# Will this change to a Trainium2 kernel pass its check?

The kernel runs 3 model parts in a row (aimv2, helium, llama1b) on the 8 cores of one Trainium2 chip. It is written with Tile and Bass and kept as a source tree under src/, which a build step joins into one file. The check builds it, runs it in the instruction-level simulator with the race detector on, and compares the outputs with a reference. The source before the change passes.

## The change

~~~diff
--- a/src/aimv2/stages.py
+++ b/src/aimv2/stages.py
@@ -8,6 +8,7 @@
 from src.llama1b import cache
 from src.llama1b import loads as l_loads
 def attention(K):
+    exchange.probe(K.X, K.A["dbg"][:, :], K.A["l_rp"][:, 0:128])
     with K.section("aimv2_attention") as (nc, A, L, W, R):
         nc.scalar.preload_act_table_set(norms.TABLES)
         loads.first(nc, A, W, K.ins, K.table)
@@ -22,7 +23,7 @@
         front.run(nc, A, L, W, R)
     K.X.move(K.A["a_mixS"][:, :, :], K.A["a_mixT"][:, :], rearrange="R e (S t) -> S e R t", sizes=dict(R=8, S=8, t=64))
 def output(K):
-    exchange.probe(K.X, K.A["dbg"][:, :], K.A["ones"][:, :])
+    exchange.probe(K.X, K.A["dbg2"][:, :], K.A["l_rp"][:, 0:128])
     with K.section("helium_twice") as (nc, A, L, W, R):
         angles.twice(nc, A, L, W)
     K.warm(8)
@@ -86,6 +87,7 @@
                dve="a_y0 a_rs0 a_x1")
     K.X.move(K.A["a_uT0"][:, :, :, :], K.A["a_u0"][:, :, :], repeat="R p k t -> S p R k t")
 def close(K):
+    exchange.probe(K.X, K.A["dbg3"][:, :], K.A["l_rp"][:, 0:128])
     with K.section("aimv2_close") as (nc, A, L, W, R):
         for p in range(2):
             s = closing.reduce(nc, A, L, R, 1, p)
--- a/src/common/consts.py
+++ b/src/common/consts.py
@@ -8,7 +8,7 @@
     AT[_n] = (_at, _at + _w)
     _at += _w
 TOTAL = _at
-TENSORS = [("consts", (128, TOTAL), BF), ("ones", (128, 128), BF), ("eps", (128, 2), F32), ("dbg", (8, 128), BF)]
+TENSORS = [("consts", (128, TOTAL), BF), ("ones", (128, 128), BF), ("eps", (128, 2), F32), ("dbg", (8, 128), BF), ("dbg2", (8, 128), BF), ("dbg3", (8, 128), BF)]
 def table():
     c = np.zeros((128, TOTAL), np.float32)
     r = np.arange(128)
--- a/src/common/kit.py
+++ b/src/common/kit.py
@@ -16,7 +16,7 @@
     def exchanges(self):
         ordered = {E.PE, E.Activation, E.DVE, E.Pool}
         self.nc.gpsimd.memset(self.A["l_rp"][:, :], 0.0)
-        with self.tc.manual_schedule(engines=ordered), exchange.opened(self.tc, [self.A[n][:] for n in RECEIVED] + [self.A['dbg'][:]], 40) as self.X:
+        with self.tc.manual_schedule(engines=ordered), exchange.opened(self.tc, [self.A[n][:] for n in RECEIVED] + [self.A[n][:] for n in ('dbg', 'dbg2', 'dbg3')], 60) as self.X:
             yield
     def warm(self, count):
         with self.section("warm") as (nc, A, L, W, R):
~~~

## Review

The change adds two probe exchanges, moves the probe source from ones to l_rp and raises the number passed to exchange.opened from 40 to 60. Which lines of src/ name probe, opened, dbg or l_rp?

~~~text
$ grep -rnE 'probe|opened\(|dbg|l_rp|RECEIVED' src
src/aimv2/stages.py:25:    exchange.probe(K.X, K.A["dbg"][:, :], K.A["ones"][:, :])
src/common/kit.py:4:RECEIVED = ("a_mixS", "a_hmT0", "a_hmT1", "a_rp00", "a_rp01", "a_rp10", "a_rp11", "a_uT0", "a_uT1", "a_y0A", "h_x20", "h_x21", "h_scoutA", "h_x3A",
src/common/kit.py:5:            "h_mixA0", "h_mixA1", "h_mixA2", "h_y1A0", "h_y1A1", "h_y1A2", "l_rp")
src/common/kit.py:18:        self.nc.gpsimd.memset(self.A["l_rp"][:, :], 0.0)
src/common/kit.py:19:        with self.tc.manual_schedule(engines=ordered), exchange.opened(self.tc, [self.A[n][:] for n in RECEIVED] + [self.A['dbg'][:]], 40) as self.X:
src/common/consts.py:11:TENSORS = [("consts", (128, TOTAL), BF), ("ones", (128, 128), BF), ("eps", (128, 2), F32), ("dbg", (8, 128), BF)]
src/common/exchange.py:26:def probe(X, dst, src):
src/common/exchange.py:39:def opened(tc, outs, count):
src/llama1b/stages.py:46:    K.X.to_first(K.A["l_rp"][:, :], lambda r: [(K.A["l_rp"][16 * r:16 * r + 16, :], K.A["l_yp"][:, :])])
src/llama1b/config.py:13:    ("l_dg", (64, 64), BF), ("l_M", (128, 2, 16), BF), ("l_yp", (16, 2048), BF), ("l_rp", (128, 2048), BF), ("l_y2", (16, 2048), BF),
src/llama1b/output.py:31:        c = L.pe.up(nc.tensor.matmul(out, consts.get(A, "lane"), A["l_rp"][:, cols], start=False, stop=True))
src/llama1b/output.py:35:    L.pe.last(A["l_rp"], A["consts"])
~~~

The grep placed probe and opened in src/common/exchange.py at lines 26 and 39, and showed that l_rp is also in RECEIVED, is set by memset in kit.py line 18, is the target of to_first in src/llama1b/stages.py line 46 and is read in output.py line 31. What do probe and opened do with semaphores, queues and the number 60?

~~~text
$ cat -n src/common/exchange.py | sed -n '1,80p'
1	from contextlib import contextmanager
2	from concourse.mybir import EngineType as E
3	from concourse.replica_groups import get_cc_xor_peer_info
4	GROUPS = [list(range(8))]
5	NODE = 128
6	class Exchange:
7	    def __init__(self, tc, handle):
8	        self.tc, self.handle, self.used = tc, handle, 0
9	    def slot(self):
10	        self.used += 1
11	        return self.handle.sems[self.used - 1]
12	    def move(self, out, src, **pattern):
13	        sem = self.slot()
14	        inc = self.handle.remote_dma_broadcast_einops(out, src, remote_sem=sem, **pattern)
15	        self.handle.wait_inc(sem, inc, acquire=[out])
16	    def to_first(self, out, pairs):
17	        sem, total = self.slot(), sum(bin(peer(r, r).peer_dma_mask).count("1") * len(pairs(r)) for r in range(8))
18	        for arm in self.tc.SwitchCoreId([E.Pool], n=NODE):
19	            rank = arm.logical % 8
20	            to = peer(arm.logical, rank)
21	            for dst, src in pairs(rank):
22	                self.handle.remote_dma(dst, src, remote_sem=sem, pid=to.peer_pid, routing_id=to.peer_routing_id,
23	                                       dma_engine_mask=to.peer_dma_mask)
24	            if rank == 0:
25	                self.handle.wait_inc(sem, total, acquire=[out])
26	def probe(X, dst, src):
27	    slots = [X.slot() for _ in range(8)]
28	    for arm in X.tc.SwitchCoreId([E.Pool], n=NODE):
29	        rank = arm.logical % 8
30	        to = peer(arm.logical, rank)
31	        X.handle.remote_dma(dst[rank:rank + 1, :], src[0:1, :], remote_sem=slots[rank], pid=to.peer_pid, routing_id=to.peer_routing_id,
32	                            dma_engine_mask=to.peer_dma_mask)
33	        if rank == 0:
34	            for r in range(8):
35	                X.handle.wait_inc(slots[r], bin(peer(r, r).peer_dma_mask).count("1"), acquire=[dst], block_collective=True)
36	def peer(core, distance):
37	    return get_cc_xor_peer_info(core, distance)
38	@contextmanager
39	def opened(tc, outs, count):
40	    with tc.collective(replica_groups=GROUPS, shared_outs=outs, sems=count) as handle:
41	        yield Exchange(tc, handle)
~~~

Each probe takes 8 slots, sends one row from every core to dst rows on rank 0 and lets rank 0 wait on Pool with block_collective; slot() indexes handle.sems without reuse. What order of memset and collective does kit.py set?

~~~text
$ cat -n src/common/kit.py | sed -n '1,70p'
1	from contextlib import contextmanager
2	from concourse.mybir import EngineType as E
3	from src.common import arena, consts, exchange, lanes, pe, ring, stream
4	RECEIVED = ("a_mixS", "a_hmT0", "a_hmT1", "a_rp00", "a_rp01", "a_rp10", "a_rp11", "a_uT0", "a_uT1", "a_y0A", "h_x20", "h_x21", "h_scoutA", "h_x3A",
5	            "h_mixA0", "h_mixA1", "h_mixA2", "h_y1A0", "h_y1A1", "h_y1A2", "l_rp")
6	class Kit:
7	    def __init__(self, tc, ins, tables):
8	        self.tc, self.nc, self.ins = tc, tc.nc, ins
9	        self.A = arena.Arena(self.nc)
10	        self.A.plan(*tables)
11	        self.table = self.nc.inline_tensor(consts.table(), "consts")
12	        self.L = lanes.Lanes(tc, 12)
13	        self.W, self.R = stream.Stream(self.nc, self.A, self.L), ring.Ring(self.A, range(7))
14	        self.X, self.pid = None, None
15	    @contextmanager
16	    def exchanges(self):
17	        ordered = {E.PE, E.Activation, E.DVE, E.Pool}
18	        self.nc.gpsimd.memset(self.A["l_rp"][:, :], 0.0)
19	        with self.tc.manual_schedule(engines=ordered), exchange.opened(self.tc, [self.A[n][:] for n in RECEIVED] + [self.A['dbg'][:]], 40) as self.X:
20	            yield
21	    def warm(self, count):
22	        with self.section("warm") as (nc, A, L, W, R):
23	            pe.warm(nc, A, L, count)
24	    @contextmanager
25	    def section(self, name):
26	        with self.L.section(name):
27	            self.W.open()
28	            self.R.open()
29	            self.A.ready.clear()
30	            yield self.nc, self.A, self.L, self.W, self.R
~~~

The probes would take 24 slots in all. How many move and to_first sites does src/ hold, so that the slots can be counted against 60?

~~~text
$ grep -rnE '\.move\(|to_first\(|\.slot\(|exchanges\(|stages\.|def (attention|output|close)\(' src
src/aimv2/stages.py:10:def attention(K):
src/aimv2/stages.py:23:    K.X.move(K.A["a_mixS"][:, :, :], K.A["a_mixT"][:, :], rearrange="R e (S t) -> S e R t", sizes=dict(R=8, S=8, t=64))
src/aimv2/stages.py:24:def output(K):
src/aimv2/stages.py:44:        K.X.move(K.A[f"a_hmT{h}"][:, :, :, :], K.A[f"a_hm{h}"][:, :, :], repeat="R p k t -> S p R k t")
src/aimv2/stages.py:52:    K.X.move(K.A[f"a_rp{h}{p}"][:, :, :, :], K.A[f"a_yp{h}{p}"][:, :, :, :].rearrange("p s k t -> p (s k t)"),
src/aimv2/stages.py:87:    K.X.move(K.A["a_uT0"][:, :, :, :], K.A["a_u0"][:, :, :], repeat="R p k t -> S p R k t")
src/aimv2/stages.py:88:def close(K):
src/aimv2/stages.py:97:    K.X.move(K.A["a_uT1"][:, :, :, :], K.A["a_u1"][:, :, :], repeat="R p k t -> S p R k t")
src/aimv2/stages.py:103:        K.X.move(K.A["h_x20"][:, 0, :], K.A["a_rows0"][16:32, :, :].rearrange("t c n -> t (c n)"), rearrange="R t (S n) -> S (R t) n",
src/aimv2/stages.py:106:        K.X.move(K.A["h_x21"][:, :, :], K.A["a_rows1"][:, :, :].rearrange("t c n -> t (c n)"),
src/aimv2/stages.py:110:    K.X.to_first(y0[:, 2 * h:2 * h + 2, :], lambda r: [(y0[16 * r:16 * r + 16, 2 * h + i, :], rows[16 * i:16 * i + 16, 0, :]) for i in range(2)])
src/aimv2/loads.py:14:def output(nc, A, W, ins, cs):
src/schedule.py:10:    with K.exchanges():
src/common/kit.py:16:    def exchanges(self):
src/common/exchange.py:13:        sem = self.slot()
src/common/exchange.py:16:    def to_first(self, out, pairs):
src/common/exchange.py:17:        sem, total = self.slot(), sum(bin(peer(r, r).peer_dma_mask).count("1") * len(pairs(r)) for r in range(8))
src/common/exchange.py:27:    slots = [X.slot() for _ in range(8)]
src/llama1b/stages.py:43:def output(K):
src/llama1b/stages.py:46:    K.X.to_first(K.A["l_rp"][:, :], lambda r: [(K.A["l_rp"][16 * r:16 * r + 16, :], K.A["l_yp"][:, :])])
src/llama1b/loads.py:16:def output(nc, A, W, ins):
src/helium/stages.py:24:        K.X.move(K.A["h_scoutA"][:, :, :, :], K.A["h_scout"][:, :, :], repeat="R p h t -> S p R h t")
src/helium/stages.py:28:    K.X.move(K.A[f"h_mixA{i}"][:, :, :, :], K.A[f"h_mix{i}"][:, :, :], repeat="R p h t -> S p R h t")
src/helium/stages.py:34:    K.X.move(K.A["h_x3A"][:, :, :, :], K.A["h_x3"][:, :, :], repeat="R p n t -> S p R n t")
src/helium/stages.py:35:def output(K, i):
src/helium/stages.py:39:    K.X.to_first(y1[:, :, :], lambda r: [(y1[:, r, :], K.A[f"h_y1{i}"][:, :])])
src/helium/loads.py:13:def output(nc, A, W, ins):
~~~

The grep lists the move and to_first sites in aimv2, helium and llama1b stages and one use of exchanges in src/schedule.py line 10; loops are not yet counted. In what order, and how often, does schedule.py run the stages?

~~~text
$ cat -n src/schedule.py | sed -n '1,60p'
1	from src.aimv2 import config as a_config
2	from src.aimv2 import stages as aimv2
3	from src.common import consts, kit
4	from src.helium import config as h_config
5	from src.helium import stages as helium
6	from src.llama1b import config as l_config
7	from src.llama1b import stages as llama
8	def run(tc, ins, outs):
9	    K = kit.Kit(tc, ins, (consts.TENSORS, a_config.TENSORS, h_config.TENSORS, l_config.TENSORS))
10	    with K.exchanges():
11	        aimv2.attention(K)
12	        llama.constants(K)
13	        aimv2.output(K)
14	        aimv2.first_up(K)
15	        aimv2.down(K, 0, 0)
16	        aimv2.down(K, 0, 1)
17	        aimv2.second_up(K)
18	        aimv2.down(K, 1, 0)
19	        aimv2.down(K, 1, 1)
20	        helium.project(K, 0)
21	        helium.turn(K, 0)
22	        aimv2.close(K)
23	        helium.weights(K, 0)
24	        llama.keys(K, range(0, 4))
25	        aimv2.rows(K, 0)
26	        helium.mix(K, 0)
27	        llama.merge(K)
28	        llama.keys(K, range(4, 8))
29	        aimv2.rows(K, 1)
30	        helium.scout(K)
31	        helium.send(K, 0)
32	        helium.project(K, 1)
33	        llama.gain(K)
34	        helium.turn(K, 1)
35	        aimv2.result(K, 0)
36	        aimv2.result(K, 1)
37	        llama.project(K)
38	        helium.weights(K, 1)
39	        helium.weights(K, 2)
40	        llama.weights(K)
41	        helium.mix(K, 1)
42	        llama.values(K)
43	        llama.mix(K)
44	        helium.mix(K, 2)
45	        llama.output(K)
46	        for i in range(3):
47	            helium.output(K, i)
48	        llama.total(K)
49	        results(K, outs)
50	def results(K, outs):
51	    nc, A = K.nc, K.A
52	    with K.tc.If(K.pid == 0):
53	        nc.sync.dma_start(out=outs[0][:, :].rearrange("(i p) n -> p i n", p=128), in_=A["a_y0A"][:, :, :])
54	        for i in range(3):
55	            nc.sync.dma_start(out=outs[1][i * 128:(i + 1) * 128, :], in_=A[f"h_y1A{i}"][:, :, :].rearrange("p r n -> p (r n)"))
56	        nc.sync.dma_start(out=outs[2][:, :], in_=A["l_y2"][:, :])
~~~

schedule.py runs attention first, then output at line 13, close at line 22, and llama.output and total at lines 45 and 48. Slots needed: 22 listed sends plus 24 for probes, 46 of 60. Which bytes do l_rp, dbg2 and dbg3 get from the arena, and who shares them?

~~~text
$ cat -n src/common/arena.py | sed -n '1,80p'
1	from src.common import layout
2	from src.common.dtypes import BF, F32
3	BASE = 16512
4	def width(shape, dtype):
5	    n = 2 if dtype == BF else 4
6	    for s in shape[1:]:
7	        n *= s
8	    return (n + 31) // 32 * 32
9	class Arena:
10	    def __init__(self, nc):
11	        self.nc, self.end, self.t, self.ready = nc, BASE, {}, {}
12	        self.banks = [nc.alloc_psum_tensor(f"bank{i}", (128, 512), F32) for i in range(8)]
13	    def place(self, name, shape, dtype=BF):
14	        t = self.nc.alloc_sbuf_tensor_at(name, tuple(shape), dtype, offset=self.end)
15	        self.end += width(shape, dtype)
16	        self.t[name] = t
17	        return t
18	    def plan(self, *tables):
19	        todo = {name: (shape, dtype) for table in tables for name, shape, dtype in table}
20	        for generations in layout.REGIONS:
21	            start = top = self.end
22	            for names in generations:
23	                self.end = start
24	                for name in names:
25	                    self.place(name, *todo.pop(name))
26	                top = max(top, self.end)
27	            self.end = top
28	        for name, (shape, dtype) in todo.items():
29	            self.place(name, shape, dtype)
30	    def __getitem__(self, name):
31	        return self.t[name]
32	    def f32(self, b):
33	        return self.banks[b][:, :]
34	    def bf16(self, b):
35	        return self.banks[b][:, :].bitcast(BF)
~~~

The arena places the regions of layout.REGIONS first and the remaining tensors one after the other from the end. Which generations of layout.REGIONS hold l_rp, and which tensors overlay it?

~~~text
$ cat -n src/common/layout.py | sed -n '1,60p'
1	REGIONS = (
2	    (("a_x", "a_hs", "a_hT", "a_wq", "a_wk", "a_wv", "a_qT", "a_kT", "a_v", "a_p", "a_pT", "a_mixT"),
3	     ("a_yp00", "a_yp01", "a_yp10", "a_yp11", "a_sil0", "a_sil1", "a_hid0", "a_hid1", "l_K2", "l_V", "l_w")),
4	    (("a_wo",),
5	     ("l_KT", "l_wo")),
6	    (("h_wq", "h_wk", "h_wv"),
7	     ("h_qb", "h_t2", "h_qr", "h_p0", "h_p1", "h_p2", "l_wk", "l_pT", "l_dg", "l_vx", "l_M", "l_kn", "l_a", "l_b")),
8	    (("l_K",),
9	     ("h_pT0", "h_pT1", "h_pT2", "l_p", "a_rows0")),
10	    (("a_wg", "a_wu", "a_wd"),
11	     ("l_V2", "l_yp", "l_qk", "l_v", "a_rows1"),
12	     ("l_y2",)),
13	)
~~~

layout.py lists no region with l_rp, ones or dbg, so l_rp lies in the tail and shares its bytes with no other arena tensor. Hazards now open: an l_rp read against its remote write or the memset, slots, and blocking waits. Which files define collective, wait_inc with block_collective, remote_dma and manual_schedule for a Tile context?

~~~text
$ grep -rnE 'def (collective|wait_inc|remote_dma|remote_dma_broadcast_einops|manual_schedule|SwitchCoreId|_?acquire)\b|block_collective: bool|shared_outs:' lib/concourse
(library or docs, not printed)
~~~

Those matches named tile.py line 692 for shared_outs and 727 for wait_inc. What do shared_outs and wait_inc order?

~~~text
$ cat -n lib/concourse/tile.py | sed -n '680,759p'
(library or docs, not printed)
~~~

The handle definition precedes; tile.py line 1108 was named for remote_dma. Does remote_dma treat its source as a tracked read?

~~~text
$ cat -n lib/concourse/tile.py | sed -n '1108,1187p'
(library or docs, not printed)
~~~

tile.py shows that a wait with block_collective runs on Pool and that for a remote_dma given no local_sem, as in exchange.py, Tile picks the semaphore whose completion frees the source. The probes stand outside sections. How does lanes.py order a section's work, and can the new blocking waits close a cycle?

~~~text
$ cat -n src/common/lanes.py | sed -n '1,80p'
1	from contextlib import contextmanager
2	class Lane:
3	    def __init__(self, home, name):
4	        self.home, self.sem, self.n, self.seen = home, home.tc.alloc_semaphore(name), 0, {}
5	    def up(self, ins, by=1):
6	        ins.then_inc(self.sem, by)
7	        self.n += by
8	        return self.n
9	    def hold(self, engine, n):
10	        if n > self.seen.get(engine.engine, 0):
11	            engine.wait_ge(self.sem, n)
12	            self.seen[engine.engine] = n
13	    def last(self, *tensors):
14	        self.home.done.setdefault((self.sem, self.n), []).extend(t[:] for t in tensors)
15	class Lanes:
16	    def __init__(self, tc, loads):
17	        self.tc, self.done = tc, None
18	        self.pe, self.act, self.dve, self.pool = (Lane(self, n) for n in ("pe", "act", "dve", "pool"))
19	        self.loads = [Lane(self, f"load{i}") for i in range(loads)]
20	    def ends(self, A, **names):
21	        for lane, text in names.items():
22	            getattr(self, lane).last(*(A[name] for name in text.split()))
23	    @contextmanager
24	    def section(self, name):
25	        lanes = [self.pe, self.act, self.dve, self.pool, *self.loads]
26	        for lane in lanes:
27	            lane.n, lane.seen = 0, {}
28	        self.done = {}
29	        with self.tc.tile_critical(name=name, done=self.done):
30	            yield
31	            for lane in lanes:
32	                if lane.n:
33	                    self.done.setdefault((lane.sem, lane.n), [])
34	        self.done = None
~~~

lanes.py makes each section a tile_critical whose lane counts restart at zero; its hold() puts a wait on the engine passed to it when n exceeds what that engine has already seen. l_rp is written by to_first in src/llama1b/stages.py line 46. Which tensors does that stage touch, and is there another write of l_rp?

~~~text
$ cat -n src/llama1b/stages.py | sed -n '36,60p'
36	def weights(K):
37	    with K.section("llama1b_weights") as (nc, A, L, W, R):
38	        new, old, n = scoring.run(nc, A, L, R, 0)
39	        scoring.weights(nc, A, L, R, new, old, n)
40	def mix(K):
41	    with K.section("llama1b_mix") as (nc, A, L, W, R):
42	        mixing.run(nc, A, L, R, mixing.turn(nc, A, L, R, 0), 0)
43	def output(K):
44	    with K.section("llama1b_output") as (nc, A, L, W, R):
45	        projection.parts(nc, A, L, R, 0)
46	    K.X.to_first(K.A["l_rp"][:, :], lambda r: [(K.A["l_rp"][16 * r:16 * r + 16, :], K.A["l_yp"][:, :])])
47	def total(K):
48	    with K.section("llama1b_total") as (nc, A, L, W, R):
49	        projection.total(nc, A, L, R, projection.residual(nc, A, L, R))
~~~

stages.py lines 43 to 46 show that l_rp is written by to_first after llama1b_output, and the first grep shows its read in output.py line 31, with no other local writer in the listed src/ lines than the memset. The slot bound stays unread. Does the changed kernel pass the check with three probes and 46 slots of 60?

## Verdict

1. The change adds probes at attention and close, reads l_rp instead of ones, adds dbg2 and dbg3, and asks for 60 slots.
2. Source: kit.py line 18 zeroes l_rp on Pool before opened; l_rp is in shared_outs, and layout.py lists no overlay for it. The tracked send likely waits for the memset, though the Rust code that adds this edge was not read.
3. Later overwrite: to_first writes l_rp on rank 0 after close. Row 0 is rank 0's own write, and its Pool has by then waited for its own probe (exchange.py lines 33 to 35).
4. Counts: each probe takes eight fresh slots, one per sender. The listed sends need 22 and the probes 24, so 46 of 60. The library's bound on slots was not printed, so refusal stays open.
5. Deadlock weighs most: rank 0's Pool blocks until eight sends arrive. Each core issues its probe send before it waits, and the other cores have no probe wait, so each wait looks back in program order. No cycle appears.

Forecast: passes.

## The check

~~~text
tile_stack_aimv2_helium_llama1b.py: 43 modules, 1391 lines
Relative error of output 0 in the simulator: 3.955e-03
Relative error of output 1 in the simulator: 6.541e-03
Relative error of output 2 in the simulator: 7.869e-03
1 passed
~~~

## What the pass rests on

The run passed with all three outputs compared, so the changed kernel stands. The choice that weighs most is likely the source: l_rp is zeroed before opened, while norms.py line 9 sets ones on Pool. Where in attention, relative to the probe at its top, are ones and eps first set?

~~~text
$ cat -n src/aimv2/stages.py | sed -n '8,30p'
8	from src.llama1b import cache
9	from src.llama1b import loads as l_loads
10	def attention(K):
11	    exchange.probe(K.X, K.A["dbg"][:, :], K.A["l_rp"][:, 0:128])
12	    with K.section("aimv2_attention") as (nc, A, L, W, R):
13	        nc.scalar.preload_act_table_set(norms.TABLES)
14	        loads.first(nc, A, W, K.ins, K.table)
15	        norms.constants(nc, A, L)
16	        loads.output(nc, A, W, K.ins, (0, 1))
17	        K.pid = nc.sync.partition_id()
18	        loads.second(nc, A, W, K.ins, K.pid)
19	        loads.output(nc, A, W, K.ins, (2, 3))
20	        loads.third(nc, A, W, K.ins, K.table)
21	        h_loads.small(nc, A, W, K.ins)
22	        l_loads.small(nc, A, W, K.ins)
23	        front.run(nc, A, L, W, R)
24	    K.X.move(K.A["a_mixS"][:, :, :], K.A["a_mixT"][:, :], rearrange="R e (S t) -> S e R t", sizes=dict(R=8, S=8, t=64))
25	def output(K):
26	    exchange.probe(K.X, K.A["dbg2"][:, :], K.A["l_rp"][:, 0:128])
27	    with K.section("helium_twice") as (nc, A, L, W, R):
28	        angles.twice(nc, A, L, W)
29	    K.warm(8)
30	    with K.section("aimv2_output") as (nc, A, L, W, R):
~~~

The stage text gives the order of the calls inside attention; it calls norms.constants at line 15, and no line of norms.py is printed so far. Which function is it, and which lines of src/common/norms.py call it or name ones?

~~~text
$ grep -rnE 'norms\.(constants|setup|consts|prepare|init|fill|ready|[a-z_]+\(nc, A, L\))|"ones"|^def .*|import norms' src/common/norms.py
6:def constants(nc, A, L):
9:    L.pool.up(nc.gpsimd.memset(A["ones"][:, :], 1.0))
10:    L.pool.last(A["eps"], A["ones"])
13:def root(nc, A, L, sums, out, n, eps):
18:def square_sum(nc, L, x, junk, out):
20:def scale_rows(nc, L, out, x, factor):
~~~

stages.py line 11 places the first probe above the section, and line 15 calls norms.constants, whose line 9 in norms.py sets ones; so ones has no write before that probe, while kit.py line 18 zeroes l_rp earlier. Does the check reject a first probe that sends from ones instead of l_rp?

The first probe at src/aimv2/stages.py line 11 is safe because it sends from l_rp, which kit.py line 18 zeroes on Pool before exchange.opened. The patch takes away that choice of source and sends from ones. ones is set by norms.constants, called at line 15 inside the section that follows the probe. The send should then read SBUF bytes that no instruction has written, on the cores that reach it, and the run should stop with a bad read of ones.

~~~diff
--- a/src/aimv2/stages.py
+++ b/src/aimv2/stages.py
@@ -8,7 +8,7 @@
 from src.llama1b import cache
 from src.llama1b import loads as l_loads
 def attention(K):
-    exchange.probe(K.X, K.A["dbg"][:, :], K.A["l_rp"][:, 0:128])
+    exchange.probe(K.X, K.A["dbg"][:, :], K.A["ones"][:, :])
     with K.section("aimv2_attention") as (nc, A, L, W, R):
         nc.scalar.preload_act_table_set(norms.TABLES)
         loads.first(nc, A, W, K.ins, K.table)
~~~

Bad read: the kernel likely builds, and then the simulator reports an uninitialized read of ones by the remote send of the first probe, before any output is compared.

~~~text
tile_stack_aimv2_helium_llama1b.py: 43 modules, 1391 lines
E   concourse.bass_interp.WorkerFailure: Worker process crashed during simulation: 7 (exit code 1), 8 (exit code 1)
E   Worker 7 raised RuntimeError: Attempt to read data for sbuf tensor timed_kernel/ones_153 (id: 65) accessed memory that's uninitialized [len(self.mem_ids) = 144]
E   caused by RuntimeError: in instruction I-240: OpDebugInfo(OpDebugInfoData { op_name: None, tensorizer_id: None, filename: Some("tile_stack_aimv2_helium_llama1b.py"), lineno: Some(484), bass_funcname: Some("common_exchange__probe"), kernel_name: Some("test_tile_stack_aimv2_helium_llama1b:timed_kernel"), 
E   (The other workers' errors are in this exception's `raised`, and on stderr.)
1 failed
~~~

## Why

The first probe, at src/aimv2/stages.py line 11, sends from l_rp, which src/common/kit.py line 18 zeroes on Pool before exchange.opened. ones is not set until norms.constants, called at line 15 of stages.py inside the section after that probe. With ones as the source of that one probe, the kernel was built, and worker 7 (core 6) stopped in common_exchange__probe on an uninitialized read of ones; with l_rp it passed. The runs thus bear out the choice of source, but do not isolate the order of memset and send, the eight slots per probe, the count of 60 or rank 0's blocking waits. In these runs, and in the source before the change, probes held where their source was set earlier in the program; the one whose source was set later failed.

Read before the verdict: src/common/exchange.py:1-80, src/common/kit.py:1-70, src/schedule.py:1-60, src/common/arena.py:1-80, src/common/layout.py:1-60, lib/concourse/tile.py:680-759, lib/concourse/tile.py:1108-1187, src/common/lanes.py:1-80, src/llama1b/stages.py:36-60.
